# Will this change to a Trainium2 kernel pass its check?

The kernel runs 3 model parts in a row (llama1b, internvit, internlm) on the 8 cores of one Trainium2 chip. It is written with Tile and Bass and kept as a source tree under src/, which a build step joins into one file. The check builds it, runs it in the instruction-level simulator with the race detector on, and compares the outputs with a reference. The source before the change passes.

## The change

~~~diff
--- a/src/common/consts.py
+++ b/src/common/consts.py
@@ -6,8 +6,9 @@
     nc, a, pool = e.nc, e.arena, e.pool
     one, low, dig = a.x1[:, 0:128], a.x1[:, 128:256], a.x1[:, 256:384].rearrange("p (i b) -> p i b", b=8)
     nc.gpsimd.memset(one, 1.0)
-    pool.wait(pool.mark(nc.gpsimd.memset(low, 0.0)))
-    e.at["queued"] = pool.mark(diagonal(nc, dig, one.rearrange("p (i b) -> p i b", b=8), [[-1, 16], [-16, 8]]))
+    e.at["queued"] = pool.mark(nc.gpsimd.memset(low, 0.0))
+    pool.wait(e.at["queued"])
+    diagonal(nc, dig, one.rearrange("p (i b) -> p i b", b=8), [[-1, 16], [-16, 8]])
     pool.wait(pool.mark(diagonal(nc, one, one, [[-1, 128]])))
     e.at["ident"] = pool.mark(nc.gpsimd.tensor_copy(out=a.ident[:], in_=one))
     e.at["eps"] = pool.mark(nc.gpsimd.memset(a.eps[:], 1e-6))
@@ -16,10 +17,12 @@
     e.at["mask"] = pool.mark(nc.gpsimd.tensor_copy(out=a.mask[:], in_=low))
     for place, value in ((a.z, 0.0), (a.v[:, :, :, 64:65], 1.0), (a.vecrows, 0.0)):
         nc.gpsimd.memset(place[:], value)
-    pool.mark(nc.gpsimd.memset(a.pick[:], 0.0))
+    e.at["fills"] = pool.mark(nc.gpsimd.memset(a.pick[:], 0.0))
+def pads(e):
+    nc, a, pool = e.nc, e.arena, e.pool
     pool.settle()
     for place, value in ((a.kT[64:128], 0.0), (a.kT[64:65], 1.0), (a.qT[64:128], 0.0)):
-        e.at["pads"] = e.at["fills"] = pool.mark(nc.gpsimd.memset(place, value))
+        e.at["pads"] = pool.mark(nc.gpsimd.memset(place, value))
         pool.settle()
 def bias_rows(e):
     nc, a, pool = e.nc, e.arena, e.pool
--- a/src/orders.py
+++ b/src/orders.py
@@ -1,5 +1,5 @@
 ATTENTION1 = """
-    N0 F0 y0 P0 f0 z0 F1 k0 R0 f1 Q1 h0 H0 F2 R1 f2 S0 h1 Q2 D0 H1 R2 M0 S1 D1 T0 Q3 h2 H2 M1 V0 R3 S2 X0 D2 T1 W0 h3 M2 V1 H3 X1 T2
+    F0 N0 w3 y0 P0 f0 z0 F1 k0 R0 f1 Q1 h0 H0 F2 R1 f2 S0 h1 Q2 D0 H1 R2 M0 S1 D1 T0 Q3 h2 H2 M1 V0 R3 S2 X0 D2 T1 W0 h3 M2 V1 H3 X1 T2
     Q4 R4 V2 W1 X2 h4 S3 H4 D3 W2 S4 D4 q5 M3 k5 R5 T3 h5 A0 H5 V3 C0 M4 E0 X3 T4 B0 S5 J5 V4 K5 W3 X4 M5 W4 T5 g0 V5 u0 X5 p0 g1 W5
     u1 p1"""
 HIDDEN = "G2 A1 C1 E1 G3 g4 B1 u4 p4 G5 G6 G7 I0 I1 I2 I3 I4 I5 I6 I7"
--- a/src/steps.py
+++ b/src/steps.py
@@ -32,7 +32,9 @@
     e.stream.want(*held[:n])
     del held[:n]
 def after_early(e, step, pid, held):
-    if step == "k0":
+    if step == "N0":
+        consts.pads(e)
+    elif step == "k0":
         consts.picker(e)
     elif step == "F2":
         rotary.load(e, 3, 6)
~~~

## Review

The diff moves the pads fills out of the constants function into a new function pads, run after step N0, and moves the queued and fills marks. What do the full constants functions look like, and which waits stand around each memset?

~~~text
$ cat -n src/common/consts.py | sed -n '1,60p'
1	from src.common.names import AXIS, OP
2	MASKED = -float(2**30)
3	def diagonal(nc, out, in_, pattern, fill=0.0, op=OP.is_equal, base=0):
4	    return nc.gpsimd.affine_select(out=out, in_=in_, pattern=pattern, compare_op=op, fill=fill, base=base, channel_multiplier=1)
5	def fill(e):
6	    nc, a, pool = e.nc, e.arena, e.pool
7	    one, low, dig = a.x1[:, 0:128], a.x1[:, 128:256], a.x1[:, 256:384].rearrange("p (i b) -> p i b", b=8)
8	    nc.gpsimd.memset(one, 1.0)
9	    pool.wait(pool.mark(nc.gpsimd.memset(low, 0.0)))
10	    e.at["queued"] = pool.mark(diagonal(nc, dig, one.rearrange("p (i b) -> p i b", b=8), [[-1, 16], [-16, 8]]))
11	    pool.wait(pool.mark(diagonal(nc, one, one, [[-1, 128]])))
12	    e.at["ident"] = pool.mark(nc.gpsimd.tensor_copy(out=a.ident[:], in_=one))
13	    e.at["eps"] = pool.mark(nc.gpsimd.memset(a.eps[:], 1e-6))
14	    e.at["half"] = pool.mark(nc.gpsimd.memset(a.half[:], -0.5))
15	    pool.wait(pool.mark(diagonal(nc, low, low, [[-1, 128]], MASKED, OP.is_ge)))
16	    e.at["mask"] = pool.mark(nc.gpsimd.tensor_copy(out=a.mask[:], in_=low))
17	    for place, value in ((a.z, 0.0), (a.v[:, :, :, 64:65], 1.0), (a.vecrows, 0.0)):
18	        nc.gpsimd.memset(place[:], value)
19	    pool.mark(nc.gpsimd.memset(a.pick[:], 0.0))
20	    pool.settle()
21	    for place, value in ((a.kT[64:128], 0.0), (a.kT[64:65], 1.0), (a.qT[64:128], 0.0)):
22	        e.at["pads"] = e.at["fills"] = pool.mark(nc.gpsimd.memset(place, value))
23	        pool.settle()
24	def bias_rows(e):
25	    nc, a, pool = e.nc, e.arena, e.pool
26	    one = a.x1[:, 400:432]
27	    pool.wait(pool.mark(nc.gpsimd.memset(one, 1.0)))
28	    pool.wait(pool.mark(diagonal(nc, a.bias49[:], one, [[0, 32]], base=-49)))
29	    pool.wait(pool.mark(diagonal(nc, one, one, [[0, 32]], base=-48)))
30	    groups = lambda x: x.rearrange("p (g n) -> p g n", g=4)
31	    ident, ones = groups(a.x1[:, 0:128]), one.unsqueeze(1).broadcast_to([128, 4, 32])
32	    e.at["bias rows"] = pool.mark(nc.gpsimd.tensor_tensor(out=groups(a.biased[:]), in0=ident, in1=ones, op=OP.add))
33	    pool.settle()
34	def picker(e):
35	    nc, a, dve = e.nc, e.arena, e.dve
36	    dig, ones = a.x1[:, 256:384].rearrange("p (i b) -> p i b", b=8), a.x1[:, 384:400]
37	    dve.wait(e.at["pads"])
38	    dve.wait(dve.mark(nc.vector.tensor_reduce(out=ones, in_=dig, axis=AXIS.X, op=OP.add)))
39	    e.at["pick"] = dve.mark(nc.vector.tensor_copy(out=a.pick[:, 96:112], in_=ones))
~~~

Lines 10, 19 and 22 showed that queued was marked on the select into dig and that fills and pads shared the last mark; picker waits for pads at line 37 before it reads dig. Which code in src/ waits for queued, fills, pads and ident, or calls the constants functions?

~~~text
$ grep -rnE '"(queued|fills|pads|ident|mask|eps|half|pick|bias rows)"|consts\.|\.queued|\.pads' src
src/llama/front.py:24:        pe.wait(loaded, e.at["ident"])
src/llama/attention.py:6:    softmax.scores(e, C, t, [e.at["heads", t], e.at["mask"], e.at["pads"]])
src/llama/middle.py:23:    e.pe.wait(e.at["pick"])
src/llama/middle.py:24:    dve.wait(e.at["own", half], e.at["pick"])
src/internvit/fold.py:26:    gate = e.gate("bias rows", [a.y0, a.brow])
src/internvit/middle.py:9:    e.pe.wait(e.at["bias row"], e.at["bias rows"], e.at["y0 right", 0])
src/schedule.py:17:    consts.fill(e)
src/schedule.py:18:    e.sp.wait(e.at["queued"])
src/internlm/front.py:16:    pool.wait(m, e.at["half"])
src/common/norm.py:4:    act.wait(ready, e.at["eps"])
src/common/norm.py:9:    pool.wait(ready, e.at["half"])
src/common/consts.py:10:    e.at["queued"] = pool.mark(diagonal(nc, dig, one.rearrange("p (i b) -> p i b", b=8), [[-1, 16], [-16, 8]]))
src/common/consts.py:12:    e.at["ident"] = pool.mark(nc.gpsimd.tensor_copy(out=a.ident[:], in_=one))
src/common/consts.py:13:    e.at["eps"] = pool.mark(nc.gpsimd.memset(a.eps[:], 1e-6))
src/common/consts.py:14:    e.at["half"] = pool.mark(nc.gpsimd.memset(a.half[:], -0.5))
src/common/consts.py:16:    e.at["mask"] = pool.mark(nc.gpsimd.tensor_copy(out=a.mask[:], in_=low))
src/common/consts.py:22:        e.at["pads"] = e.at["fills"] = pool.mark(nc.gpsimd.memset(place, value))
src/common/consts.py:32:    e.at["bias rows"] = pool.mark(nc.gpsimd.tensor_tensor(out=groups(a.biased[:]), in0=ident, in1=ones, op=OP.add))
src/common/consts.py:37:    dve.wait(e.at["pads"])
src/common/consts.py:39:    e.at["pick"] = dve.mark(nc.vector.tensor_copy(out=a.pick[:, 96:112], in_=ones))
src/common/vectors.py:25:    e.sp.wait(e.at["fills"])
src/common/places.py:9:    "ident": (TOP, [128, 128], BF),
src/common/places.py:10:    "mask": (TOP + 256, [128, 128], BF),
src/common/places.py:11:    "pick": (TOP + 512, [128, 208], BF),
src/common/places.py:16:    "eps": (TOP + 2560, [128, 1], F32),
src/common/places.py:20:    "half": (TOP + 113408, [128, 1], F32),
src/steps.py:36:        consts.picker(e)
src/steps.py:43:        consts.bias_rows(e)
~~~

The grep showed waits for queued at src/schedule.py:18, for fills at src/common/vectors.py:25, and for pads at src/llama/attention.py:6 and src/common/consts.py:37. What does src/steps.py run for step N0, F0 and w3, with what code behind each letter?

~~~text
$ cat -n src/steps.py | sed -n '1,80p'
1	from src.common import consts, rank0, vectors, warm
2	from src.internlm import down as lm_down
3	from src.internlm import front as lm_front
4	from src.internlm import tail as lm_tail
5	from src.internlm import up as lm_up
6	from src.internvit import attention as iv_attention
7	from src.internvit import down as iv_down
8	from src.internvit import fold as iv_fold
9	from src.internvit import front as iv_front
10	from src.internvit import middle as iv_middle
11	from src.internvit import project as iv_project
12	from src.internvit import tail as iv_tail
13	from src.internvit import up as iv_up
14	from src.llama import attention, early, front, hidden, middle, rotary, tail
15	EARLY = {
16	    "N": early.norm, "P": early.spread, "F": front.columns, "f": front.factors, "Q": front.project, "q": front.queries, "y": front.queries_first, "z": front.queries_last, "k": front.keys_values, "R": rotary.products,
17	    "h": rotary.sums, "H": rotary.heads, "S": attention.scores, "D": attention.maxima, "J": attention.maxima_first, "K": attention.maxima_last,
18	    "M": attention.max_rows, "T": attention.weights, "V": attention.values, "X": attention.columns, "W": attention.output,
19	    "A": middle.residual, "C": middle.factors, "E": middle.scale, "B": middle.spread, "G": lambda e, j: hidden.run(e, 0, j), "I": lambda e, j: hidden.run(e, 1, j),
20	    "g": lambda e, j: hidden.gate(e, 0, j), "u": lambda e, j: hidden.up(e, 0, j), "p": lambda e, j: hidden.multiply(e, 0, j), "w": warm.keep,
21	}
22	LATE = {
23	    "L": tail.left, "a": tail.sum_left, "n": iv_front.norm, "p": iv_front.spread, "R": lambda e, i: (tail.right(e, 2 * i), tail.right(e, 2 * i + 1)), "r": tail.right, "Y": tail.sum_right,
24	    "Q": iv_project.run, "v": iv_project.value_rows, "S": iv_attention.scores, "D": iv_attention.maxima, "M": iv_attention.max_rows,
25	    "T": iv_attention.weights, "V": iv_attention.values, "X": iv_attention.columns, "W": iv_attention.output,
26	    "N": iv_middle.norm, "P": iv_middle.spread, "U": iv_up.run, "G": iv_down.run, "Z": iv_tail.run,
27	    "b": rank0.part, "w": warm.keep, "y": lm_front.norm, "z": lm_front.spread, "K": lm_up.run, "J": lm_down.run, "O": lm_tail.run,
28	}
29	EXP, LN_EXP, GELU = "exp_and_others", "natural_log_exp_and_others", "gelu_apprx_tanh_and_others"
30	def more(e, held, n, mark):
31	    e.sp.wait(mark)
32	    e.stream.want(*held[:n])
33	    del held[:n]
34	def after_early(e, step, pid, held):
35	    if step == "k0":
36	        consts.picker(e)
37	    elif step == "F2":
38	        rotary.load(e, 3, 6)
39	        vectors.load_biases(e)
40	        vectors.load_gains(e, [n for n in vectors.GAINS if n != "llama1b_g_a"], e.nc.sync)
41	        more(e, held, 2, e.at["hE", "got"])
42	    elif step == "Q2":
43	        consts.bias_rows(e)
44	    elif step == "W0":
45	        vectors.turn_biases(e)
46	    elif step == "W2":
47	        for half in range(2):
48	            middle.load(e, pid, half)
49	    elif step == "A0":
50	        more(e, held, 1, e.at["o2", "got"])
51	    elif step == "B0":
52	        more(e, held, 2, e.at["h0", "got"])
53	    elif step == "B1":
54	        more(e, held, len(held), e.at["h1", "got"])
55	    elif step == "u1":
56	        more(e, held, 4, e.at["o5", "got"])
57	    elif step == "W5":
58	        through = [lane.last() for lane in (e.pe, e.act, e.dve, e.pool)]
59	        e.stream.join(12, *through)
60	        e.stream.join(13, *through)
61	    elif step == "I0":
62	        tail.clear(e)
63	        iv_fold.run(e, 0, [e.at["columns", 1]])
64	    elif step == "I4":
65	        iv_fold.run(e, 1, [e.at["fold", 0]])
66	    elif step == "I7":
67	        e.at["hTB free"] = e.pe.last()
68	        e.nc.scalar.preload_act_table_set(LN_EXP)
69	SENDS = {
70	    "L2": lambda e: tail.send_left(e, 0), "L4": lambda e: tail.send_left(e, 1), "L5": lambda e: tail.send_left(e, 2),
71	    "b0": lambda e: tail.send_right(e, 0, 2), "r7": lambda e: tail.send_right(e, 2, 4), "P0": lambda e: tail.send_right(e, 4, 5),
72	    "W0": lambda e: iv_attention.send(e, 0, 1), "W2": lambda e: iv_attention.send(e, 1, 3), "W4": lambda e: iv_attention.send(e, 3, 5),
73	    "G0": lambda e: (iv_down.send(e, 0, 1), tail.send_right(e, 5, 7)), "G2": lambda e: iv_down.send(e, 1, 3), "G4": lambda e: iv_down.send(e, 3, 5),
74	}
75	TABLES = {"N1": GELU}
76	def after_late(e, step):
77	    halves = {"R": f"r{2 * int(step[1:]) + 1}"}.get(step[0], step)
78	    if halves in SENDS:
79	        SENDS[halves](e)
80	    if step in TABLES:
~~~

The same grep placed the wait for queued at src/schedule.py:18, directly after the fill call. What is issued after that wait?

~~~text
$ cat -n src/schedule.py | sed -n '1,70p'
1	from concourse import mybir
2	from src import orders, steps
3	from src.common import consts, rank0, vectors, warm
4	from src.common.env import Env
5	from src.common.names import BF
6	from src.common.sections import section
7	from src.internlm import plan as lm_plan
8	from src.internvit import plan as iv_plan
9	from src.llama import early, plan, rotary
10	def start(e):
11	    loads = [*plan.loads(e.ins), *iv_plan.loads(e.ins), *lm_plan.loads(e.ins)]
12	    e.stream.want(loads[0])
13	    vectors.load_gains(e, ["llama1b_g_a"], e.nc.scalar)
14	    early.load(e)
15	    warm.start(e, 12)
16	    e.nc.scalar.preload_act_table_set(steps.EXP)
17	    consts.fill(e)
18	    e.sp.wait(e.at["queued"])
19	    e.stream.want(*loads[1 : plan.FIRST])
20	    rotary.load(e, 0, 3)
21	    return loads[plan.FIRST :]
22	def in_flight(*parts):
23	    return [way + part for way in ("got_", "sent_") for part in parts]
24	def run(tc, ins, outs):
25	    e = Env(tc, ins, outs)
26	    nc = tc.nc
27	    e.y = rank0.buffers(nc, BF)
28	    queues = {mybir.EngineType.SP, mybir.EngineType.Activation}
29	    with tc.manual_schedule(engines=queues):
30	        with section(e, "main", ["load29", "load30", "load31"]):
31	            held = start(e)
32	            pid = nc.sync.partition_id()
33	            steps.run_early(e, orders.ATTENTION1 + " " + orders.HIDDEN, pid, held)
34	            steps.run_late(e, orders.HAND_OVER)
35	            steps.run_late(e, orders.LAYER2)
36	        rank0.store(e, nc.sync, pid, "y0", (1, 6))
37	        with section(e, "layer2", ["load33", *in_flight("y1a", "y1b")]):
38	            steps.run_late(e, orders.LAYER2B)
39	        rank0.store(e, nc.sync, pid, "y0", (0, 6), rank0.RIGHT)
40	        rank0.store(e, nc.sync, pid, "y0", (0, 1))
41	        rank0.store(e, nc.sync, pid, "y1a")
42	        rank0.store(e, nc.sync, pid, "y1b")
43	        with section(e, "layer3", in_flight("y2a", "y2b")):
44	            e.dve.mark(nc.vector.memset(e.arena.small2[:, 60:61], 0.0))
45	            steps.run_late(e, orders.LAYER3)
46	        for side in range(2):
47	            rank0.store_side(e, nc.sync, pid, side)
~~~

Line 20 of src/steps.py maps w to warm.keep, and line 16 maps N to early.norm and F to front.columns; src/schedule.py:15 and 17 run warm.start before fill. Which tile and PSUM bank does warm.keep use, and does it wait for anything that the new w3 would break?

~~~text
$ cat -n src/common/warm.py | sed -n '1,40p'
1	def start(e, n):
2	    a = e.arena
3	    e.pe.wait(e.dve.mark(e.nc.vector.memset(a.blank[:], 0.0)))
4	    b = e.banks.next(e.pe)
5	    for _ in range(n):
6	        ins = e.nc.tensor.matmul(out=b.f[:], lhsT=a.blank[:, 0:128], rhs=a.blank[:], start=True, stop=True)
7	    b.free = e.pe.mark(ins)
8	def keep(e, n):
9	    a, b = e.arena, e.banks.next(e.pe)
10	    for _ in range(4 * n):
11	        ins = e.nc.tensor.matmul(out=b.f[:, 0:208], lhsT=a.ident[:], rhs=a.pick[:], start=True, stop=True)
12	    b.free = e.pe.mark(ins)
~~~

The order moves F0 ahead of N0, and src/llama/front.py:24 waits for ident. Which marks and tiles do front.columns and its neighbours read?

~~~text
$ cat -n src/llama/front.py | sed -n '1,75p'
1	from src.common import vectors
2	from src.common.stream import view
3	from src.common.names import AF
4	from src.common.norm import inv_rms
5	from src.common.turn import scaled, turn
6	from src.llama import early
7	from src.llama.config import DIRECT, TILES, WIDTH
8	def factors(e, t):
9	    nc, a, act = e.nc, e.arena, e.act
10	    x, ss = e.stream.tensor(("x", t))[:, 0:WIDTH], a.small[:, t : t + 1]
11	    act.wait(e.stream.mark["x", t])
12	    e.at["squared", t] = act.mark(nc.scalar.activation(out=a.junk[:], in_=x, func=AF.Square, scale=WIDTH**-0.5, accum_out=ss))
13	    e.at["rs", t] = inv_rms(e, a.small[:, 8 + t : 9 + t], ss, e.at["squared", t])
14	    release(e, t)
15	def release(e, t):
16	    if ("squared", t) in e.at and ("x turned", t) in e.at:
17	        e.stream.release(("x", t), e.at["x turned", t], e.at["squared", t])
18	def columns(e, t):
19	    a, pe, dve = e.arena, e.pe, e.dve
20	    x, loaded = e.stream.tensor(("x", t))[:, 0:WIDTH], e.stream.mark["x", t]
21	    block, g = x.rearrange("p (f k) -> p k f", k=16), vectors.gain(e, "llama1b_g_a")
22	    for h in range(2):
23	        b = e.banks.next(pe)
24	        pe.wait(loaded, e.at["ident"])
25	        turned = turn(e, b, [block[:, 8 * h + k, :] for k in range(8)])
26	        dve.wait(turned, e.at["llama1b_g_a"], e.at.get(("qkv", t - 2)))
27	        out, ks = a.xT[:, t % 2, 8 * h : 8 * h + 8, :], slice(8 * h, 8 * h + 8)
28	        b.free, e.at["xT", t, h] = scaled(e, out, b.b[:].rearrange("p (k n) -> p k n", n=128), g[:, ks])
29	    e.at["x turned", t] = turned
30	    release(e, t)
31	def project(e, t):
32	    queries(e, t)
33	    keys_values(e, t)
34	def tokens(e, t, k):
35	    if t < DIRECT:
36	        return e.arena.xT[:, t % 2, k, :], e.at["xT", t, k // 8]
37	    return early.turned(e, t, k), e.at["hE", "got"]
38	def queries(e, t, part=slice(0, 16)):
39	    pe, wq = e.pe, view(e.stream.tensor("w_q"), [16, 256])
40	    if part.start == 0:
41	        e.at["q", t] = e.banks.next(pe)
42	    for k in range(16)[part]:
43	        x, ready = tokens(e, t, k)
44	        pe.wait(ready, e.stream.mark["w_q", k // 8])
45	        e.nc.tensor.matmul(out=e.at["q", t].f[:, 0:256], lhsT=x, rhs=wq[:, k, :], start=k == 0, stop=k == 15)
46	def queries_first(e, t):
47	    queries(e, t, slice(0, 8))
48	def queries_last(e, t):
49	    queries(e, t, slice(8, 16))
50	def keys_values(e, t):
51	    nc, a, pe, act = e.nc, e.arena, e.pe, e.act
52	    b, wkv = e.at["q", t], view(e.stream.tensor("w_kv"), [2, 16, 64])
53	    pe.wait(e.stream.mark["w_kv"])
54	    for k in range(16):
55	        ins = nc.tensor.matmul(out=b.f[:, 256:384], lhsT=tokens(e, t, k)[0], rhs=wkv[:, :, k, :], start=k == 0, stop=k == 15)
56	    e.at["qkv", t] = pe.mark(ins)
57	    if t == TILES - 1:
58	        e.stream.release("w_q", e.at["qkv", t])
59	        e.stream.release("w_kv", e.at["qkv", t])
60	        for slot in (10, 11):
61	            e.stream.join(slot, e.at["qkv", t])
62	    act.wait(e.at["qkv", t], e.at.get(("rs", t)), e.at.get(("turned", t - 2)))
63	    rs = a.small[:, 8 + t : 9 + t] if t < DIRECT else 1.0
64	    e.at["qk", t] = act.mark(nc.scalar.activation(out=a.qk[:, t % 2], in_=b.f[:, 0:320], func=AF.Copy, scale=rs))
65	    b.free = e.at["v", t] = act.mark(nc.scalar.activation(out=a.v[:, t, 0, 0:64], in_=b.f[:, 320:384], func=AF.Copy, scale=rs))
~~~

Steps N and P come from src/llama/early.py by src/steps.py:16. On which engines does early.norm put its work, which tiles does it touch, and does it name anything that F0 sets or needs?

~~~text
$ cat -n src/llama/early.py | sed -n '1,60p'
1	from src.common import vectors
2	from src.common.names import AF, CORES, OP
3	from src.common.norm import inv_rms, over_rms
4	from src.common.turn import columns
5	from src.llama.config import DIRECT, WIDTH
6	ROWS = slice(0, 48)
7	def load(e):
8	    g, a = e.nc.gpsimd, e.arena
9	    gate = e.gate("early", [a.xE])
10	    for arm in g.switch_core_id(n=512):
11	        first = 128 * DIRECT + 48 * (arm.logical % CORES)
12	        g.dma_start(out=a.xE[ROWS, :], in_=e.ins["llama1b_x"][first : first + 48, :]).then_inc(gate.sem, 16)
13	    e.at["early"] = gate.raise_by(16)
14	def norm(e, _=0):
15	    nc, a, act = e.nc, e.arena, e.act
16	    ss, rs = a.small[ROWS, 46:47], a.small[ROWS, 47:48]
17	    act.wait(e.at["early"])
18	    squared = act.mark(nc.scalar.activation(out=a.xnE[ROWS, :], in_=a.xE[ROWS, :], func=AF.Square, scale=WIDTH**-0.5, accum_out=ss))
19	    e.at["normedE"] = over_rms(e, a.xE, a.xnE, rs, ROWS, 0, inv_rms(e, rs, ss, squared, ROWS))
20	def spread(e, _=0):
21	    nc, a, dve, g = e.nc, e.arena, e.dve, vectors.gain(e, "llama1b_g_a")
22	    dve.wait(e.at["llama1b_g_a"])
23	    def evacuate(b, k0, turned):
24	        dve.wait(turned)
25	        src = b.b[:].rearrange("p (k j) -> p j k", k=8)[:, ROWS, :]
26	        gain = g[:, k0 : k0 + 8].unsqueeze(1).broadcast_to([128, 48, 8])
27	        return dve.mark(nc.vector.tensor_tensor(out=a.hsE[:, :, k0 : k0 + 8], in0=src, in1=gain, op=OP.mult))
28	    last = columns(e, a.xnE, ROWS, 16, e.at["normedE"], evacuate)
29	    e.exchange.send("hE", a.hE[:], a.hsE[:].rearrange("p j k -> p (j k)"), [a.hE, a.hsE], [last], repeat="R p f -> S p R f")
30	def turned(e, t, k):
31	    first = 128 * (t - DIRECT)
32	    return e.arena.hE[:].rearrange("p r (j k) -> p (r j) k", k=16)[:, first : first + 128, k]
~~~

src/common/warm.py:11 lets the tensor engine read ident and pick with no wait, and early.norm waits on ACT. Open hazards: pick read at w3 before its Pool memset, picker's DVE write of pick, bytes of kT, qT and x1 shared, early queued, later pads. Where are the uses of pick and warm?

~~~text
$ grep -rnE 'a\.pick|\bw[0-9]+\b|warm\.|def (run_early|inv_rms|over_rms|turn|scaled|columns|settle|wait|mark|last|next|fence)|^class |\bpool\.wait|a\.(x1|kT|qT)\b' src
src/llama/tail.py:21:    e.pool.wait(e.at["columns", 1])
src/llama/tail.py:36:        b.free = dve.mark(nc.vector.tensor_tensor(out=out[:, :, c, :], in0=pairs(b.f[rw, :]), in1=pairs(rows.half_of(a.x1, half)[rw, p]), op=OP.add))
src/llama/front.py:18:def columns(e, t):
src/llama/early.py:30:def turned(e, t, k):
src/llama/attention.py:19:def columns(e, t):
src/llama/middle.py:21:    recv, x1, sq = a.recvB if half else a.recvA, rows.half_of(a.x1, half), a.small[:, 40:44]
src/llama/middle.py:38:    pool.wait(e.at["squared1", half])
src/llama/middle.py:42:    pool.wait(add(sq[:, 0:2], sq[:, 0:2], sq[:, 2:4]))
src/llama/middle.py:47:    e.at["normed1", half] = over_rms(e, rows.half_of(a.x1, half), a.xn, a.small[:, 45:46], slice(0, 128), 1024, e.at["rs1", half], [e.at.get(("columns", half - 1))])
src/llama/rotary.py:14:    pool.wait(e.at["qk", t], e.at["trig", t], e.at.get(("turned", t - 1)))
src/internvit/front.py:15:    pool.wait(e.at["hTB free"])
src/internvit/fold.py:11:    pool.wait(gate.raise_by(16))
src/internvit/fold.py:13:        pool.wait(e.stream.mark["w2_down"])
src/internvit/fold.py:18:        pool.wait(gate.raise_by(16))
src/internvit/attention.py:14:def columns(e, u):
src/schedule.py:15:    warm.start(e, 12)
src/internlm/down.py:12:        w, banks = view(e.stream.tensor(("w3", "down", q)), [8, 512]), [e.banks.next(e.pe) for _ in places]
src/internlm/down.py:13:        e.pe.wait(e.stream.mark["w3", "down", q])
src/internlm/front.py:16:    pool.wait(m, e.at["half"])
src/internlm/plan.py:8:            out.append((("w3", c, s), lambda t, src=src: [(view(t, [4, 1024]), src)]))
src/internlm/plan.py:10:    return out + [(("w3", "down", q), lambda t, q=q: down(t, q)) for q in range(4)]
src/internlm/up.py:11:        pairs = [(view(e.stream.tensor(("w3", name, k // 4)), [4, 1024])[:, k % 4, at : at + 128], a.h4T[:, 0:N, 16 * k : 16 * k + 16], e.stream.mark["w3", name, k // 4]) for k in range(16)]
src/common/mix.py:20:def columns(e, c, t):
src/common/turn.py:2:def turn(e, bank, pieces, width=128):
src/common/turn.py:9:def columns(e, src, rows, blocks, ready, evacuate):
src/common/turn.py:16:def scaled(e, out, src, gain, bias=None):
src/common/norm.py:7:def inv_rms(e, out, x, ready, rows=slice(0, 128), eps=1e-6):
src/common/norm.py:9:    pool.wait(ready, e.at["half"])
src/common/norm.py:11:        pool.wait(pool.mark(nc.gpsimd.tensor_scalar(out=out, in0=x, scalar1=eps, scalar2=None, op0=OP.add)))
src/common/norm.py:33:def over_rms(e, x, out, rs, rw, cut, ready, free=()):
src/common/warm.py:11:        ins = e.nc.tensor.matmul(out=b.f[:, 0:208], lhsT=a.ident[:], rhs=a.pick[:], start=True, stop=True)
src/common/config.py:3:class Attention:
src/common/arena.py:3:class Arena:
src/common/banks.py:2:class Bank:
src/common/banks.py:5:class Banks:
src/common/banks.py:9:    def next(self, lane):
src/common/stream.py:2:class Stream:
src/common/lanes.py:2:class Lane:
src/common/lanes.py:5:    def mark(self, ins):
src/common/lanes.py:9:    def last(self):
(66 lines in all)
~~~

The lines of src/common/consts.py use x1, pick, kT and qT, and src/common/places.py holds the offsets. Which tiles share bytes with pick, kT, qT, x1, xE and xnE, and could a pads fill moved behind early.norm hit another live tile?

~~~text
$ cat -n src/common/places.py | sed -n '1,80p'
1	from math import prod
2	from src.common.names import BF, F32
3	SLOT, SLOTS = 8192, 12
4	NOW = 10
5	TOP = SLOT * SLOTS
6	LATE = (TOP + 96448, TOP + 104640, TOP + 22048)
7	PLAN = {
8	    "hE": (SLOT * NOW, [128, 8, 768], BF),
9	    "ident": (TOP, [128, 128], BF),
10	    "mask": (TOP + 256, [128, 128], BF),
11	    "pick": (TOP + 512, [128, 208], BF),
12	    "cols": (TOP + 928, [128, 8], F32),
13	    "gains": (TOP + 960, [128, 80], BF),
14	    "z": (TOP + 1312, [128, 2, 4, 65], BF),
15	    "small": (TOP + 2368, [128, 48], F32),
16	    "eps": (TOP + 2560, [128, 1], F32),
17	    "small2": (TOP + 112832, [128, 64], F32),
18	    "biased": (TOP + 113088, [128, 128], BF),
19	    "bias49": (TOP + 113344, [128, 32], BF),
20	    "half": (TOP + 113408, [128, 1], F32),
21	    "x1": (TOP + 2592, [128, 2048], F32),
22	    "own0": (TOP + 10784, [128, 2048], BF),
23	    "own1": (TOP + 86560, [128, 2048], BF),
24	    "y0": (TOP + 10784, [128, 2048], BF),
25	    "xn": (TOP + 14880, [128, 1024], BF),
26	    "junk": (TOP + 14880, [128, 2048], BF),
27	    "xn2": (TOP + 14880, [128, 1024], BF),
28	    "brow": (TOP + 16928, [33, 1024], BF),
29	    "hs": (TOP + 18976, [128, 2, 16, 48], BF),
30	    "vecrows": (TOP + 18976, [128, 128], BF),
31	    "hs2a": (TOP + 18976, [128, 8, 32], BF),
32	    "hs2b": (TOP + 19488, [128, 8, 48], BF),
33	    "hs3a": (TOP + 20256, [128, 8, 16], BF),
34	    "hs3b": (TOP + 20512, [128, 8, 64], BF),
35	    "hs4": (TOP + 21536, [128, 16, 16], BF),
36	    "blank": (TOP + 22048, [128, 512], BF),
37	    "hTA": (TOP + 22048, [128, 8, 768], BF),
38	    "silu": (TOP + 34336, [128, 2, 384], F32),
39	    "pT": (TOP + 37408, [128, 2, 6, 4, 128], BF),
40	    "xE": (TOP + 49696, [128, 2048], BF),
41	    "xnE": (TOP + 53792, [128, 2048], BF),
42	    "hsE": (TOP + 57888, [128, 48, 16], BF),
43	    "part": (TOP + 49696, [128, 3, 2048], BF),
44	    "recvA": (TOP + 61984, [128, 3, 2048], BF),
45	    "recvB": (TOP + 74272, [128, 3, 2048], BF),
46	    "xT": (TOP + 86560, [128, 2, 16, 128], BF),
47	    "qkT": (TOP + 94752, [128, 5, 768], BF),
48	    "v": (TOP + 102432, [128, 6, 1, 65], BF),
49	    "qk": (TOP + 103232, [128, 2, 5, 64], F32),
50	    "rot_a": (TOP + 105792, [128, 5, 64], F32),
51	    "rot_b": (TOP + 107072, [128, 5, 64], F32),
52	    "turned": (TOP + 108352, [128, 2, 5, 64], BF),
53	    "trig": (TOP + 109632, [128, 3, 6, 32], BF),
54	    "mix": (TOP + 110784, [128, 2, 4, 64], BF),
55	    "mixT": (TOP + 111808, [128, 2, 2, 128], BF),
56	    "hTB": (TOP + 37408, [128, 8, 768], BF),
57	    "hid": (TOP + 49696, [128, 8, 768], BF),
58	    "partL": (TOP + 61984, [128, 5, 1024], BF),
59	    "recvL": (TOP + 72224, [128, 5, 1024], BF),
60	    "recvR": (TOP + 22048, [128, 7, 1024], BF),
61	    "flat": (TOP + 91680, [128, 1024], BF),
62	    "h2Ta": (TOP + 36384, [128, 8, 256], BF),
63	    "h2Tb": (TOP + 40480, [128, 8, 384], BF),
64	    "v2": (TOP + 46624, [128, 5, 2, 65], BF),
65	    "v2T": (TOP + 47936, [128, 640], BF),
66	    "mix2": (TOP + 47936, [128, 2, 2, 64], BF),
67	    "mix2T": (TOP + 48448, [128, 2, 1, 128], BF),
68	    "q2T": (TOP + 82464, [128, 2, 640], BF),
69	    "k2T": (TOP + 85024, [128, 2, 640], BF),
70	    "p2T": (TOP + 66080, [128, 2, 5, 2, 128], BF),
71	    "part2": (TOP + 36384, [128, 5, 1024], BF),
72	    "recv2": (TOP + 72224, [128, 5, 1024], BF),
73	    "wo2": (TOP + 87584, [128, 1024], BF),
74	    "partR": (TOP + 89632, [128, 2, 1024], BF),
75	    "x1b": (TOP + 87584, [128, 1024], F32),
76	    "h3Ta": (TOP + 93728, [128, 8, 128], BF),
77	    "h3Tb": (TOP + 36384, [128, 8, 512], BF),
78	    "hid2": (TOP + 82464, [128, 4, 640], BF),
79	    "recvM": (TOP + 46624, [128, 1, 1024], BF),
80	    "partM": (TOP + 61984, [128, 5, 1024], BF),
~~~

Lines 8-57 of src/common/places.py give pick bytes TOP+512 to TOP+928 and qkT TOP+94752 to TOP+102432, with xE and xnE apart from both. The grep did not print the lane methods beyond mark and last. How do mark, wait and settle of a Lane order work between and within engines?

~~~text
$ cat -n src/common/lanes.py | sed -n '1,50p'
1	from src.common.names import AF, OP
2	class Lane:
3	    def __init__(self, tc, eng, name):
4	        self.eng, self.name, self.sem, self.count, self.seen = eng, name, tc.alloc_semaphore(name), 0, {}
5	    def mark(self, ins):
6	        ins.then_inc(self.sem, 1)
7	        self.count += 1
8	        return self.sem, self.count
9	    def last(self):
10	        return self.sem, self.count
11	    def settle(self):
12	        self.wait(self.last())
13	    def wait(self, *marks):
14	        for m in marks:
15	            if m is not None and self.seen.get(m[0].num, 0) < m[1]:
16	                self.eng.wait_ge(*m)
17	                self.seen[m[0].num] = m[1]
18	    def copy(self, out, in_, scale=None):
19	        act = self.name == "act"
20	        if scale is None:
21	            return (self.eng.copy if act else self.eng.tensor_copy)(out=out, in_=in_)
22	        if act:
23	            return self.eng.activation(out=out, in_=in_, func=AF.Copy, scale=scale)
24	        return self.eng.tensor_scalar(out=out, in0=in_, scalar1=scale, scalar2=None, op0=OP.mult)
25	class Gate:
26	    def __init__(self, tc, name, tensors):
27	        self.name, self.sem, self.count, self.tensors = name, tc.alloc_semaphore(name), 0, tensors
28	    def raise_by(self, n):
29	        self.count += n
30	        return self.sem, self.count
~~~

src/common/warm.py:9 takes its PSUM bank from banks.next(e.pe), the one place in keep where the tensor engine may wait. Which mark does Banks.next wait for, and how many banks stand in the ring before the bank of w3 is one that another engine released?

~~~text
$ cat -n src/common/banks.py | sed -n '1,40p'
1	from src.common.names import BF, F32
2	class Bank:
3	    def __init__(self, ap):
4	        self.f, self.b, self.free = ap, ap.bitcast(BF), None
5	class Banks:
6	    def __init__(self, nc):
7	        self.tensor = nc.alloc_psum_tensor("banks", [128, 8, 512], F32)
8	        self.ring, self.n = [Bank(self.tensor[:, i, :]) for i in range(8)], 0
9	    def next(self, lane):
10	        b = self.ring[self.n % 8]
11	        assert b.free != "held", f"bank {self.n % 8} is taken again before its reader is known"
12	        self.n += 1
13	        lane.wait(*(b.free if isinstance(b.free, list) else [b.free]))
14	        b.free = "held"
15	        return b
16	    def row(self, n):
17	        if self.n % 8 + n > 8:
18	            self.n += -self.n % 8
19	        at = self.n % 8
20	        return self.tensor[:, at : at + n, :].rearrange("p b n -> p (b n)")
~~~

F0 calls turn and scaled at src/llama/front.py:25 and 28. Which waits do turn and scaled place, and on which engines do they run?

~~~text
$ cat -n src/common/turn.py | sed -n '1,40p'
1	from src.common.names import OP
2	def turn(e, bank, pieces, width=128):
3	    for i, piece in enumerate(pieces):
4	        n = piece.shape[0]
5	        at = bank.b[0 : piece.free_size(), width * i : width * i + n]
6	        lo = piece.start_partition()
7	        ins = e.nc.tensor.transpose(out=at, in_=piece, identity=e.arena.ident[lo : lo + n, lo : lo + n])
8	    return e.pe.mark(ins)
9	def columns(e, src, rows, blocks, ready, evacuate):
10	    block = src[:, 0 : 128 * blocks].rearrange("p (f k) -> p k f", k=blocks)
11	    e.pe.wait(*ready)
12	    for k0 in range(0, blocks, 8):
13	        b = e.banks.next(e.pe)
14	        b.free = evacuate(b, k0, turn(e, b, [block[rows, k0 + k, :] for k in range(8)]))
15	    return b.free
16	def scaled(e, out, src, gain, bias=None):
17	    nc, dve = e.nc, e.dve
18	    n = out.shape[2]
19	    wide = lambda v: v.unsqueeze(2).broadcast_to([128, v.shape[1], n])
20	    read = dve.mark(nc.vector.tensor_tensor(out=out, in0=src, in1=wide(gain), op=OP.mult))
21	    if bias is None:
22	        return read, read
23	    dve.wait(read)
24	    return read, dve.mark(nc.vector.tensor_tensor(out=out, in0=out, in1=wide(bias), op=OP.add))
~~~

Lane.wait is a threshold on one semaphore; banks number 8, so w3 (after warm.start and F0's two) takes the fourth, not yet used by another engine if none comes between; turn and scaled add no Pool wait. Not read: steps.run_early, the stream code, over_rms. Does the check report a race on pick?

## Verdict

1. The change marks queued one Pool instruction earlier, moves the pads fills behind N0, puts F0 before N0 and adds w3 (warm.keep) after N0.
2. warm.py:11 reads ident and pick (208 columns) on the tensor engine; keep has no wait except banks.next.
3. pick is filled on Pool by the last memset of fill, now marked fills. That follows ident on the same Pool semaphore, so the wait for ident (front.py:24) does not cover it.
4. Before w3 the tensor engine waits for blank (DVE), x 0 and ident. turn.py:7-8 and scaled (turn.py:20) add no Pool wait, and N0 (early.py:17-19) places none on the tensor engine. The ring has 8 banks and w3 takes the fourth, so banks.next likely adds none. P0, which waits for normedE (turn.py:11), comes after w3. A load of x 0 behind queued, if it is one, orders an even earlier Pool point.
5. The pads readers wait for pads (attention.py:6, consts.py:37), and pads still comes before k0. qkT, TOP+94752 to TOP+102432, lies apart from xE and xnE. picker's write of pick on DVE follows P0's DVE wait for turned (early.py:24), which is later than w3 on the tensor engine.
6. queued moved earlier: its effect on loads was not read in the stream code and stays open; Pool's scratch x1 likely lies outside the load slots.
7. The heaviest risk fires: the Pool write of pick and the tensor engine's read of it have no order, likely a race even if the memset finishes first in time.

Forecast: data race.

## The check

~~~text
tile_stack_llama1b_internvit_internlm.py: 51 modules, 1581 lines
E   concourse.bass_interp.WorkerRaceCondition: Worker process crashed during simulation: 1 (exit code 1), 2 (exit code 1), 3 (exit code 1), 4 (exit code 1), 5 (exit code 1), 6 (exit code 1), 7 (exit code 1), 8 (exit code 1)
E   Worker 1 raised bass_rust.RaceCondition: Single-core race (core 0)
E   READ(timed_kernel/pick_112) without proper synchronization with prior op WRITE(timed_kernel/pick_112) which is Pool instruction #19, but this READ is only synchronized with Pool instructions through #11.
E   Prior Instruction I-1258 :  PL Memset out=[dt.bfloat16@timed_kernel/pick_112_set:[[208, 128], [1, 208]]] mode=Const constant=0  update:S[pool]++1 layer=timed_kernel
E   Current Instruction I-1308 :  PE Matmult out=[dt.float32@banks_set+1536:[[4096, 128], [1, 208]]] in=[dt.bfloat16@timed_kernel/pick_112_set:[[208, 128], [1, 208]], dt.bfloat16@timed_kernel/ident_110_set:[[128, 128], [1, 128]]] start_tensor_calc=True stop_tensor_calc=True tile_size=(128, 128) tile_position=(0, 0)  layer=timed_kernel
E   Prior WRITE AP: PhysicalAccessPattern(ap=[[208, 128], [1, 208]], offset=0, dtype=dt.bfloat16, dynamic_ap_info=None, memref='timed_kernel/pick_112', memsetref='timed_kernel/pick_112_set', shape_register=None, bass_ap=None)
E   Current READ AP: PhysicalAccessPattern(ap=[[208, 128], [1, 208]], offset=0, dtype=dt.bfloat16, dynamic_ap_info=None, memref='timed_kernel/pick_112', memsetref='timed_kernel/pick_112_set', shape_register=None, bass_ap=None)
E   Shadow view of prior WRITE:45
E   Shadow view of current READ:45
E   Prior Instruction Traceback:
E     File "test_sim_stack_llama1b_internvit_internlm.py", line 1161, in test_tile_stack_llama1b_internvit_internlm
E       _rtest()
E     File "test_sim_stack_llama1b_internvit_internlm.py", line 867, in test_tile_stack_llama1b_internvit_internlm
E       _ret = tile_stack_llama1b_internvit_internlm_kernel(tc, ins, outs)
E     File "src/main.py:6, in tile_stack_llama1b_internvit_internlm_kernel
E       schedule__run(tc, ins, outs)
E     File "src/schedule.py:31, in schedule__run
E       held = schedule__start(e)
E     File "src/schedule.py:17, in schedule__start
E       common_consts__fill(e)
E     File "src/common/consts.py:20, in common_consts__fill
E       e.at["fills"] = pool.mark(nc.gpsimd.memset(a.pick[:], 0.0))
E   Current Instruction Traceback:
E     File "test_sim_stack_llama1b_internvit_internlm.py", line 1161, in test_tile_stack_llama1b_internvit_internlm
E       _rtest()
E     File "test_sim_stack_llama1b_internvit_internlm.py", line 867, in test_tile_stack_llama1b_internvit_internlm
E       _ret = tile_stack_llama1b_internvit_internlm_kernel(tc, ins, outs)
E     File "src/main.py:6, in tile_stack_llama1b_internvit_internlm_kernel
E       schedule__run(tc, ins, outs)
E     File "src/schedule.py:33, in schedule__run
E       steps__run_early(e, orders__ATTENTION1 + " " + orders__HIDDEN, pid, held)
E     File "src/steps.py:104, in steps__run_early
E       steps__EARLY[step[0]](e, int(step[1]))
E     File "src/common/warm.py:11, in common_warm__keep
E       ins = e.nc.tensor.matmul(out=b.f[:, 0:208], lhsT=a.ident[:], rhs=a.pick[:], start=True, stop=True)
E   caused by RuntimeError: in instruction I-1308: OpDebugInfo(OpDebugInfoData { op_name: None, tensorizer_id: None, filename: Some("tile_stack_llama1b_internvit_internlm.py"), lineno: Some(506), bass_funcname: Some("common_warm__keep"), kernel_name: Some("test_tile_stack_llama1b_internvit_internlm:timed_kernel"), 
E   (The other workers' errors are in this exception's `raised`, and on stderr.)
1 failed
~~~

## Finding the cause

The output answers that the read of pick is synchronized with Pool only through #11 while its memset is #19. A wait in src/common/warm.py:9 would run for every w step. Does any code in src/ reset e.at, the lane counts or seen, or call keep in a way that makes the fills mark stale?

~~~text
$ grep -rnE '\.seen|\.at = |\.at\.(clear|pop)|\bat = \{|\.count = |clear|warm\.|reset|(^| |")w[0-9]( |"|$)' src
src/llama/tail.py:20:def clear(e):
src/llama/tail.py:24:        e.at["y0 clear"] = e.pool.mark(e.nc.gpsimd.memset(e.arena.y0[lo : lo + 32, 0:1024], 0.0))
src/llama/tail.py:39:    e.dve.wait(e.at["y0 clear"])
src/internvit/fold.py:27:    e.act.wait(e.at["fold", 0], e.at["fold", 1], e.at["y0 clear"])
src/schedule.py:15:    warm.start(e, 12)
src/internlm/down.py:12:        w, banks = view(e.stream.tensor(("w3", "down", q)), [8, 512]), [e.banks.next(e.pe) for _ in places]
src/internlm/down.py:13:        e.pe.wait(e.stream.mark["w3", "down", q])
src/internlm/plan.py:8:            out.append((("w3", c, s), lambda t, src=src: [(view(t, [4, 1024]), src)]))
src/internlm/plan.py:10:    return out + [(("w3", "down", q), lambda t, q=q: down(t, q)) for q in range(4)]
src/internlm/up.py:11:        pairs = [(view(e.stream.tensor(("w3", name, k // 4)), [4, 1024])[:, k % 4, at : at + 128], a.h4T[:, 0:N, 16 * k : 16 * k + 16], e.stream.mark["w3", name, k // 4]) for k in range(16)]
src/common/rank0.py:35:    marks = [e.at[m] for m in marks if e.pool.seen.get(e.at[m][0].num, 0) < e.at[m][1]]
src/common/rank0.py:50:        e.pool.seen[sem.num] = max(count, e.pool.seen.get(sem.num, 0))
src/common/sections.py:6:    e.gates.clear()
src/common/sections.py:7:    e.stream.touched.clear()
src/common/sections.py:8:    e.arena.touched.clear()
src/common/sections.py:16:            elif all(lane.seen.get(g.sem.num, 0) < g.count for lane in e.lanes):
src/common/sections.py:22:                waited = [g for g in e.gates if g.name.startswith("got_y") and g not in on_its_own and lane.seen.get(g.sem.num, 0) >= g.count]
src/common/lanes.py:4:        self.eng, self.name, self.sem, self.count, self.seen = eng, name, tc.alloc_semaphore(name), 0, {}
src/common/lanes.py:15:            if m is not None and self.seen.get(m[0].num, 0) < m[1]:
src/common/lanes.py:17:                self.seen[m[0].num] = m[1]
src/common/env.py:14:        self.gates, self.at = [], {}
src/steps.py:20:    "g": lambda e, j: hidden.gate(e, 0, j), "u": lambda e, j: hidden.up(e, 0, j), "p": lambda e, j: hidden.multiply(e, 0, j), "w": warm.keep,
src/steps.py:27:    "b": rank0.part, "w": warm.keep, "y": lm_front.norm, "z": lm_front.spread, "K": lm_up.run, "J": lm_down.run, "O": lm_tail.run,
src/steps.py:64:        tail.clear(e)
src/orders.py:2:    F0 N0 w3 y0 P0 f0 z0 F1 k0 R0 f1 Q1 h0 H0 F2 R1 f2 S0 h1 Q2 D0 H1 R2 M0 S1 D1 T0 Q3 h2 H2 M1 V0 R3 S2 X0 D2 T1 W0 h3 M2 V1 H3 X1 T2
~~~

src/steps.py was not read past line 80, and the traceback names line 104 as the caller of keep. Does run_early put anything around a step?

~~~text
$ cat -n src/steps.py | sed -n '78,125p'
78	def after_late(e, step):
79	    halves = {"R": f"r{2 * int(step[1:]) + 1}"}.get(step[0], step)
80	    if halves in SENDS:
81	        SENDS[halves](e)
82	    if step in TABLES:
83	        e.nc.scalar.preload_act_table_set(TABLES[step])
84	    if step == "r10":
85	        e.exchange.credit("part2 free", [e.arena.h3Tb[:]], [e.at[o, "sent"] for o in ("o20", "o21", "o23")])
86	    if step == "L2":
87	        iv_front.ones(e)
88	        iv_fold.biases(e)
89	    elif step == "p1":
90	        for q in range(2):
91	            e.stream.release(("w_down", q), e.at["down"], e.at["h21", "got"])
92	    elif step == "Q1":
93	        e.stream.release("w2_qkv", e.at["qkv2", 1])
94	    elif step == "r13":
95	        e.exchange.credit("hid free", [t[:] for t in (e.arena.h4T, e.arena.recv4a, e.arena.recv4b, e.arena.y4)], [e.at["down"]])
96	    elif step == "G0":
97	        e.stream.join(14, e.at["y0 right", 0], e.at["y0 right", 1], e.at["m0", "got"])
98	    elif step == "G4":
99	        e.stream.release("w2_up", e.at["m3", "got"])
100	    elif step == "b2":
101	        lm_down.residual(e)
102	def run_early(e, order, pid, held):
103	    for step in order.split():
104	        EARLY[step[0]](e, int(step[1]))
105	        after_early(e, step, pid, held)
106	def run_late(e, order):
107	    for step in order.split():
108	        LATE[step[0]](e, int(step[1:]))
109	        after_late(e, step)
~~~

The review left over_rms unread, with inv_rms, though N0 now stands ahead of the pads fills on Pool. Which engines carry over_rms and inv_rms, and what does Pool wait for there that a fills wait on the tensor engine could hold up?

~~~text
$ cat -n src/common/norm.py | sed -n '1,60p'
1	from src.common.names import AF, OP
2	def inv_sqrt(e, out, x, scale, ready, rows=slice(0, 128)):
3	    nc, act = e.nc, e.act
4	    act.wait(ready, e.at["eps"])
5	    act.wait(act.mark(nc.scalar.activation(out=out, in_=x, func=AF.Ln, scale=scale, bias=e.arena.eps[rows, :])))
6	    return act.mark(nc.scalar.activation(out=out, in_=out, func=AF.Exp, scale=-0.5))
7	def inv_rms(e, out, x, ready, rows=slice(0, 128), eps=1e-6):
8	    nc, pool = e.nc, e.pool
9	    pool.wait(ready, e.at["half"])
10	    if eps:
11	        pool.wait(pool.mark(nc.gpsimd.tensor_scalar(out=out, in0=x, scalar1=eps, scalar2=None, op0=OP.add)))
12	        x = out
13	    return pool.mark(nc.gpsimd.tensor_tensor(out=out, in0=x, in1=e.arena.half[rows, :], op=OP.pow))
14	def layer_norm(e, halves, rw, cuts, free):
15	    nc, a, act, dve = e.nc, e.arena, e.act, e.dve
16	    st, mv = a.small2[rw, 0:12].rearrange("p (a n) -> p a n", n=6), a.small2[rw, 12:14]
17	    rs, shift = a.small2[rw, 14:15], a.small2[rw, 15:16]
18	    for i, (x, mark) in enumerate(halves):
19	        dve.wait(mark)
20	        m = dve.mark(nc.vector.bn_stats(out=st[:, i, :], in_=x))
21	    dve.wait(m)
22	    m = inv_sqrt(e, rs, mv[:, 1:2], 1.0, dve.mark(nc.vector.bn_aggr(out=mv, in_=st)), rw)
23	    dve.wait(m, *free)
24	    m = dve.mark(nc.vector.scalar_tensor_tensor(out=shift, in0=mv[:, 0:1], scalar=-1.0, in1=rs, op0=OP.mult, op1=OP.mult))
25	    act.wait(m, *free)
26	    for i, (x, _) in enumerate(halves):
27	        out, cut = a.xn2[rw, 512 * i : 512 * i + 512], cuts[i]
28	        if cut:
29	            left = dve.mark(nc.vector.tensor_scalar(out=out[:, 0:cut], in0=x[:, 0:cut], scalar1=mv[:, 0:1], scalar2=rs, op0=OP.subtract, op1=OP.mult))
30	        if cut < 512:
31	            right = act.mark(nc.scalar.activation(out=out[:, cut:512], in_=x[:, cut:512], func=AF.Identity, scale=rs, bias=shift))
32	    return left, right
33	def over_rms(e, x, out, rs, rw, cut, ready, free=()):
34	    nc, act, dve = e.nc, e.act, e.dve
35	    end, left = out.shape[1], None
36	    if cut:
37	        act.wait(ready, *free)
38	        left = act.mark(nc.scalar.activation(out=out[rw, 0:cut], in_=x[rw, 0:cut], func=AF.Copy, scale=rs))
39	    if cut == end:
40	        return [left]
41	    dve.wait(ready, *free)
42	    return left, dve.mark(nc.vector.tensor_scalar(out=out[rw, cut:end], in0=x[rw, cut:end], scalar1=rs, scalar2=None, op0=OP.mult))
~~~

The lines read show no reset of e.at, lane counts or seen, so the fills mark set in fill stays valid; run_early adds nothing around a step but after_early. N0's norm runs on Pool, ACT and DVE and, in these lines, waits for no tensor-engine mark. Does a fills wait before keep's matmuls cure the race?

The detector names pick: the Pool memset (I-1258, Pool #19) and the tensor engine's matmul in keep (I-1308), which is ordered with Pool only through #11. Line 20 of src/common/consts.py in the changed source marks the memset as fills, but src/common/warm.py:9-11 waits for no mark of pick or ident. In F0 the tensor engine waits for ident (src/llama/front.py:24), which comes before the pick memset on the same semaphore. The later Pool order reaches it in P0, through normedE (src/common/turn.py:11), after w3. The change set the race off by placing w3 right after F0 and N0 in src/orders.py:2, without adding a wait for fills. The cure keeps the order, the split of pads and the warm step.

~~~diff
--- a/src/common/warm.py
+++ b/src/common/warm.py
@@ -7,6 +7,7 @@
     b.free = e.pe.mark(ins)
 def keep(e, n):
     a, b = e.arena, e.banks.next(e.pe)
+    e.pe.wait(e.at["fills"])
     for _ in range(4 * n):
         ins = e.nc.tensor.matmul(out=b.f[:, 0:208], lhsT=a.ident[:], rhs=a.pick[:], start=True, stop=True)
     b.free = e.pe.mark(ins)
~~~

The check likely passes. The tensor engine waits for Pool's fills mark before w3, and nothing in the lines read makes fill wait for the tensor engine, so no cycle arises. The earlier queued mark remains the least examined part.

~~~text
tile_stack_llama1b_internvit_internlm.py: 51 modules, 1582 lines
Relative error of output 0 in the simulator: 4.125e-03
Relative error of output 1 in the simulator: 5.474e-03
Relative error of output 2 in the simulator: 6.628e-03
1 passed
~~~

## Why

The change places w3 after F0 and N0 in src/orders.py. Step w3 runs keep in src/common/warm.py, whose tensor-engine matmuls read ident and pick. F0's wait for ident (src/llama/front.py:24) stops short of the later Pool memset of pick in src/common/consts.py, although both marks count on the pool semaphore. The changed kernel failed with a RaceCondition: the memset is Pool instruction #19, and the read was synchronized only through #11. With one added line in keep, a tensor-engine wait for the fills mark, the check passed, the rest of the change being still in place.

In these runs, keep's read of pick in w3 raced when the tensor engine's order with Pool ended before the memset of pick, and the same order of steps passed with that wait added.

Read before the verdict: src/common/consts.py:1-60, src/steps.py:1-80, src/schedule.py:1-70, src/common/warm.py:1-40, src/llama/front.py:1-75, src/llama/early.py:1-60, src/common/places.py:1-80, src/common/lanes.py:1-50, src/common/banks.py:1-40, src/common/turn.py:1-40.
